# Will this change to a Trainium2 kernel pass its check?

The kernel runs 3 model parts in a row (pythia, gemma, granited) on the 8 cores of one Trainium2 chip. It is written with Tile and Bass and kept as a source tree under src/, which a build step joins into one file. The check builds it, runs it in the instruction-level simulator with the race detector on, and compares the outputs with a reference. The source before the change passes.

## The change

~~~diff
--- a/src/common/exchange.py
+++ b/src/common/exchange.py
@@ -77,10 +77,10 @@
                 self.cc.wait_inc(recv, arrivals(rank), acquire=[out])
         (end,) = ends
         self.exchange.sent.append((self, sent, end, source, key))
-    def to_pair(self, halves, mine):
+    def to_pair(self, halves, mine, key=None):
         self.send(lambda rank: [
             (peer, halves[:, rank % 2], mine) for peer in (rank & ~1, rank | 1)
-        ], DMA_ENGINES // 2, halves, mine, lambda rank: DMA_ENGINES)
+        ], DMA_ENGINES // 2, halves, mine, lambda rank: DMA_ENGINES, key)
     def take_own(self, out, source, parts, parts_of, key=None):
         self.send(lambda rank: [(rank, *part) for part in parts_of(rank)], 1, out, source, lambda rank: parts, key)
     def behind_arrival(self, reader):
--- a/src/gemma/layer.py
+++ b/src/gemma/layer.py
@@ -1,6 +1,7 @@
-from src.common.names import BF16, F32
+from src.common.names import BF16, F32, P
 from src.common.program import Layer
 from src.common.rows import RowLayout
+from src.gemma.config import NCH, TC
 from src.gemma.loads import all_loads
 from src.gemma.plan import SCRATCH, WINDOWS
 from src.gemma.tables import build_mask
@@ -28,5 +29,9 @@
     def build_early(self):
         self.open_window("pair")
         build_mask(self)
+        for name in ("ss_x", "r_x"):
+            self.t[name] = self.shelf("tables").tile(name, [P, NCH], F32)
         self.layout = RowLayout(self.nc, self.shelf("sums"), self.shelf("tables"), self.ident)
+    def place_tail(self):
+        self.tile("kv_mine", [P, NCH, 2, TC], BF16, "kv_mine")
 
--- a/src/gemma/plan.py
+++ b/src/gemma/plan.py
@@ -8,9 +8,9 @@
     "w_q": area(106.5, 9, "p_out", "g_k"),
     "w_o": area(115.5, 9, "p_out", "g_mid"),
     "rotary": area(124.5, 2, "p_out", "g_mid"),
-    "gain_row": area(152.5, 4.5, "p_out", "g_attn"),
+    "gain_row": area(152.5, 4.5, "p_out", "p_outb"),
     "gain_a": area(157, 4.5, "p_out", "g_k"),
-    "kv_all": area(161.5, 4, "p_out", "g_o"),
+    "kv_all": area(161.5, 4, "p_out", "g_mid"),
     "mask": area(165.5, 0.75, "p_out", "g_o"),
     "tables": area(166.25, 3.25, "p_out", "g_last"),
     "x_rows": area(169.5, 2.25, "p_out", "g_last"),
@@ -22,32 +22,32 @@
     "xT": area(57.5, 13.5, "g_attn", "g_k"),
     "qT": area(71, 2, "g_attn", "g_o"),
     "kT": area(73, 2, "g_attn", "g_o"),
-    "kv_mine": area(75, 2, "g_attn", "g_o"),
+    "kv_mine": area(55.5, 2, "p_tail", "g_o"),
     "h2T0": area(127.5, 4.5, "g_attn", "g_last"),
-    "h2T": area(132, 13.5, "g_attn", "r1e"),
+    "h2T": area(132, 13.5, "g_attn", "r1d"),
     "a_work": area(174.5, 14, "g_attn", "g_last"),
-    "q_work": area(193, 4, "g_attn", "g_o"),
-    "junk": area(147.5, 5, "g_attn", "g_j"),
+    "q_work": area(152.5, 4, "p_tail", "g_o"),
+    "junk": area(147.5, 5, "p_tail", "g_k"),
     "xT_first": area(188.5, 4.5, "p_out", "g_attn"),
     "small": area(198.5, 8.25, "g_attn", "r2e"),
     "w_gu1a": area(77.5, 15, "g_j", "r0e"),
     "w_gu1b": area(92.5, 4.5, "g_k", "r0e"),
     "w_gu1c": area(97, 7.5, "g_o", "r0e"),
-    "w_gu2a": area(57.5, 13.5, "g_o", "r1e"),
-    "w_gu2b": area(104.5, 10.5, "g_o", "r1e"),
-    "w_gu2c": area(147.5, 3, "g_o", "r1e"),
+    "w_gu2a": area(57.5, 13.5, "g_o", "r1d"),
+    "w_gu2b": area(104.5, 10.5, "g_o", "r1d"),
+    "w_gu2c": area(147.5, 3, "g_o", "r1d"),
     "act0": area(145.5, 1, "g_mid", "g_last"),
-    "act1": area(145.5, 1.5, "g_rows", "r1e"),
+    "act1": area(145.5, 1.5, "g_rows", "r1d"),
     "hid0": area(54.25, 2.25, "g_mid", "g_d3"),
     "hid1": area(47.5, 6.75, "g_rows", "r2e"),
-    "w_down00": area(150.5, 10.25, "g_o", "g_d0"),
+    "w_down00": area(150.5, 10.25, "g_mid", "g_d0"),
     "w_down01": area(115.5, 10.25, "g_late", "g_d1"),
     "w_down02": area(27, 10.25, "g_late", "g_d2"),
     "w_down03": area(37.25, 10.25, "g_last", "g_d3"),
     "w_down10": area(77.5, 10.25, "r1a", "r2e"),
-    "w_down11": area(57.5, 10.25, "r2a", "r2e"),
-    "w_down12": area(104.5, 10.25, "r2a", "r2e"),
-    "w_down13": area(132, 10.25, "r2a", "r2e"),
+    "w_down11": area(57.5, 10.25, "r1e", "r2e"),
+    "w_down12": area(104.5, 10.25, "r1e", "r2e"),
+    "w_down13": area(132, 10.25, "r1e", "r2e"),
     "recv0": area(188.5, 4.5, "g_last", "r0a"),
     "recv1": area(87.75, 4.5, "r1b", "r2e"),
     "recv2": area(92.25, 4.5, "r1b", "r2e"),
--- a/src/gemma/qkv.py
+++ b/src/gemma/qkv.py
@@ -33,7 +33,7 @@
     L.nc.scalar.activation(L.kv_mine[:, c], L.ps_kv[c][:], ACTF.Copy, scale=L.r_x[:, c : c + 1])
 def step_kvx(L, c):
     halves = L.kv_all[:, c].rearrange("p h m f -> p h (m f)")
-    L.pair.to_pair(halves, L.kv_mine[:, c].rearrange("p m f -> p (m f)"))
+    L.pair.to_pair(halves, L.kv_mine[:, c].rearrange("p m f -> p (m f)"), ("kv", c))
 def rotate(L, c, who, multiply):
     by = []
     for i, tag in enumerate(("by_cos", "by_sin")):
--- a/src/gemma/stage_attention.py
+++ b/src/gemma/stage_attention.py
@@ -16,28 +16,29 @@
     "rb": oproj.step_rb, "x1": oproj.step_x1, "yc": oproj.step_yc, "tz": oproj.step_tz, "rc": oproj.step_rc,
     "rd": oproj.step_rd, "h": oproj.step_h, "th2": oproj.step_th2, "he": oproj.step_he, "hx": oproj.step_hx,
     "w": up.step_w, "u": up.step_u, "g": up.step_g, "gm": up.step_gm,
-    "add_one_to_gains": add_one_to_gains, "take_x_rows": take_x_rows, "rows": lambda L: L.open_window("rows"),
+    "add_one_to_gains": add_one_to_gains, "xr": take_x_rows, "rows": lambda L: L.open_window("rows"),
 }
 STEPS = """
-sq0 rs0 rp0 kve0 kvx0 tx10 sq1 tx11 xe10 xe11 tx12 rs1
-xe12 rp1 k1 q0 v1 rq0 qa1 kve1 rk0 kvx1 take_x_rows rows sq2 tx20 tx21 xe20 tx22 enter_j q1 xe22 xe21 tq0 tk0 qe0 qa2 ke0
-rq1 s0 k2 th0 mm0 ex0 tx30 sq3 v2 pn0 rs2 xe30 rp2 tp0 tx31 q2 xe31 pe0 rs3 rk1 kve2 a0 tx32
-kvx2 me0 tq1 o00 qe1 o01 od00 o02 oc01 o03 od02 tk1 oc03 o04 ke1 o05 xe32 px00 rp3 o06 oc05 s1
-od06 o07 th1 od04 k3 oc07 mm1 px01 enter_k ex1 v3 pn1 rq2 qa3 kve3 kvx3 add_one_to_gains rk2 tq2 tp1 q3 pe1 qe2 tk2 a1
-ke2 rq3 me1 enter_o s2 o10 th2 o11 ap0 oc11 mm2 od10 ex2 tq3 o12 o13 ya0 od12 qe3 pn2 ts0 oc13 yg0 o14
-o15 ra0 tp2 rk3 rb0 oc15 o16 o17 warm5 px10 oc17 x10 pe2 tk3 od14 yc0 a2 od16 me2 tz0 ke3 px11 o20 rc0
-s3 rd0 od20 o21 o22 h0 oc21 o23 th3 o24 th20 mm3 o25 warm4 he0 od24 ex3 hx0 pn3 tp3 o26 pe3 od26 oc23
-o27 oc25 a3 oc27 warm4 ap1 me3 px21 o30 ya1 o31 oc31 ts1 o32 ra1 yg1 o33 rb1 od22 oc33 x11 px20 o34
-o35 od30 yc1 od32 tz1 px30 enter_mid w0 load_third rc1 rd1 h1 g0 oc35 th21 u0 he1 hx1 gm0 o36 od36 ap2 ya2 ts2 o37 ra2
-w1 rb2 oc37 od34 yg2 px31 x12 yc2 tz2 enter_late g1 u1 rc2 rd2 h2 gm1 w2 th22 g2 he2 hx2 u2 gm2 w3 g3 u3 gm3
-w4 g4 ap3 enter_last ya3 u4 gm4 ts3 ra3 yg3 rb3 x13 w5 g5 yc3 tz3 u5 gm5 rc3 rd3 h3 w6 g6 th23 he3 hx3 open_end u6 gm6
-early w7 g7 u7 gm7 w8 g8 u8 gm8
+rows tq0 qe0 rk0 tx10 xe10 tk0 ke0 tx11 s0 xe11 th0 tx12 mm0 xe12 ex0 xr0 xr1 xr2 pn0 tp0 pe0 k1 a0 me0
+o00 od00 o01 oc01 o02 od02 o03 oc03 px00 o04 od04 o05 oc05 o06 od06 o07 oc07 px01
+tx20 v1 xe20 kve1 kvx1 add_one_to_gains tx21 xe21 tx22 xe22 enter_j qa1 rs2 rp2 q1 sq3 rq1 k2 v2 xr3 kve2 kvx2 tx30 xe30 tx31 xe31
+rs3 rp3 rk1 tq1 qe1 tk1 ke1 ap0 ya0 yg0 s1 th1 tx32 xe32 enter_k mm1 ts0 ra0 rb0 ex1 qa2 x10 pn1 yc0 tp1 pe1 tz0
+rc0 rd0 a1 me1 q2 h0 rq2 th20 he0 hx0
+k3 rk2 tk2 ke2 tq2 qe2 o10 od10 o11 oc11 s2 th2 o12 od12 o13 oc13 px10 mm2 v3 ex2 kve3 kvx3 o14 od14 o15 oc15 pn2
+o16 od16 o17 oc17 px11 tp2 pe2 qa3 a2 me2 q3 rq3 enter_o o20 od20 o21 oc21 tq3 qe3 o22 od22 o23 oc23 px20 rk3
+o24 od24 o25 oc25 tk3 ke3 o26 od26 o27 oc27 px21 s3 th3 mm3 ex3 pn3
+enter_mid w0 load_third g0 tp3 pe3 u0 gm0 a3 me3 ap1 ya1 yg1 w1 g1 ts1 ra1 rb1 x11 u1 gm1 yc1 tz1 rc1 rd1 h1
+o30 od30 o31 oc31 o32 od32 o33 oc33 px30 th21 he1 hx1 o34 od34 o35 oc35 o36 od36 o37 oc37 px31 w2 g2 u2 gm2
+ap2 ya2 yg2 enter_late ts2 ra2 rb2 x12 w3 g3 yc2 tz2 rc2 rd2 h2 u3 gm3 th22 he2 hx2 w4 g4 u4 gm4 ap3 enter_last ya3 yg3
+ts3 ra3 rb3 x13 w5 g5 yc3 tz3 rc3 rd3 h3 u5 gm5 th23 he3 hx3 open_end w6 g6 u6 gm6 early w7 g7 u7 gm7 w8 g8 u8 gm8
 """
 def enter_j(L):
-    L.exchange.settle_key("x_rows")
+    for c in range(3):
+        L.exchange.settle_key(("x_rows", c))
     L.arena.enter("g_j")
     L.loads.until("gate_up10")
 def enter_k(L):
+    L.exchange.settle_key(("x_rows", 3))
     L.arena.enter("g_k")
     L.loads.until("gate_up11")
 def enter_o(L):
@@ -50,6 +51,8 @@
     for key in ("gate_up22", "w_down00"):
         L.loads.until(key)
 def enter_mid(L):
+    for c in range(NCH):
+        L.exchange.settle_key(("kv", c))
     L.arena.enter("g_mid")
     L.hid = {0: L.place("hid0", [P, MJ, 1, TC], BF16)}
 def enter_late(L):
@@ -68,11 +71,11 @@
 def first_steps(L, y0):
     L.x = y0
     step = lambda do: lambda *numbers: do(L, *numbers)
-    return {name: step(TABLE[name]) for name in ("tx", "xe", "k", "v", "qa")}
+    steps = {name: step(TABLE[name]) for name in "tx xe sq rs rp k v kve kvx qa q rq".split()}
+    return {**steps, "exp": lambda: L.nc.scalar.preload_act_table_set("exp_and_others")}
 def run(L, others):
     alloc_rows(L)
     L.qT = L.place("qT", [P, 2, NCH, TC], BF16)
     L.kT = L.place("kT", [P, 2, NCH, TC], BF16)
-    L.kv_mine = L.place("kv_mine", [P, NCH, 2, TC], BF16)
     run_script(STEPS, {**TABLE, **others, "open_end": open_first}, L, nc=L.nc)
 
--- a/src/gemma/tables.py
+++ b/src/gemma/tables.py
@@ -14,15 +14,12 @@
     L.gain_a = L.place("gain_a", [P, KD, TC], BF16)
     L.nc.vector.tensor_scalar(L.gain_a[:], raw[:].unsqueeze(2).to_broadcast([P, KD, TC]), 1.0, None, ALU.add)
 def alloc_rows(L):
-    L.ss_x = L.small("ss_x", [P, NCH], F32)
-    L.r_x = L.small("r_x", [P, NCH], F32)
     L.gains = L.small("gains", [P, 3, DS], F32)
     L.x1 = L.small("x1", [P, NCH, DS], F32)
 def add_one_to_gains(L):
     L.nc.gpsimd.tensor_scalar(L.gains[:], L.gains_raw[:], 1.0, None, ALU.add)
-def take_x_rows(L):
-    for c in range(NCH):
-        L.x.own_rows(L.pair, L.x_rows[:, c, :], c, DS, "x_rows")
+def take_x_rows(L, c):
+    L.x.own_rows(L.pair, L.x_rows[:, c, :], c, DS, ("x_rows", c))
 def rotary(L, i, c):
     return L.rotary[0][:, i, 0, :] if c == 0 else L.rotary[1][:, i, c - 1, :]
 
--- a/src/granited/stage_decoder.py
+++ b/src/granited/stage_decoder.py
@@ -14,13 +14,13 @@
 )
 ORDERS = (
     "kv q score r0b open0 L2 soft V20 turn mix r0c L1 tanh V21 M2 U30 U31 G3 V30 input out "
-    "r0d L9 V31 M3 U40 U41 G4 V40 V41 M4 gate_up silu r0e L5 U50 U51 G5 V50 V51 M5 down send ahead "
-    "next0 next1 next2 next3 U60",
-    "r1a L5 kv q score r1b W1 L3 O soft V60 turn mix r1c L2 tanh U61 G6 V61 M6 U70 U71 G7 out r1d L2 V70 V71 M7 U80 U81 G8 "
-    "gate_up silu r1e L4 V80 V81 M8 D10 D11 X10 down send ahead next0 next1 next2 next3 D20 D21 X20 D30 D31 X30",
-    "r2a open1 W1 L1 kv q score r2b W1 L1 soft D12 turn mix tanh D13 X11 D22 D23 X21 D32 D33 X31 r2c W1 L5 out "
-    "D14 D15 X12 D24 D25 X22 D34 D35 X32 D16 D17 X13 D26 D27 X23 r2d gate_up silu D36 D37 X33 S1 N1 F1 S2 N2 F2 "
-    "r2e down last S3 N3 F3 stores_behind Y1 Y2 Y3",
+    "r0d L9 V31 M3 U40 U41 G4 V40 V41 M4 gate_up silu r0e L5 U50 U51 G5 V50 V51 M5 U60 U61 G6 down send ahead "
+    "next0 next1 next2 next3 V60 V61 M6",
+    "r1a L5 kv q score r1b W1 L3 O soft U70 turn mix r1c L2 tanh U71 G7 V70 V71 M7 out r1d L2 U80 U81 G8 V80 V81 M8 "
+    "gate_up silu r1e L4 W1 D10 D11 X10 D20 D21 X20 D30 D31 X30 down send ahead next0 next1 next2 next3",
+    "r2a open1 W1 L1 kv q score r2b W1 L1 soft D12 turn mix tanh D13 X11 D22 D23 X21 D32 D33 X31 r2c L5 out "
+    "D14 D15 X12 D24 D25 X22 D34 D35 X32 r2d gate_up silu D16 D17 X13 D26 D27 X23 D36 D37 X33 S1 N1 F1 "
+    "r2e down last S2 N2 F2 S3 N3 F3 stores_behind Y1 Y2 Y3",
 )
 def begin(L, y):
     L.nc.scalar.preload_act_table_set(LN_EXP)
--- a/src/pythia/plan.py
+++ b/src/pythia/plan.py
@@ -18,16 +18,16 @@
     "mixt": area(185, 3, "p_attn", "p_outb"),
     "mix": area(188, 1.25, "p_attn", "p_up"),
     "tables": area(189.25, 3.75, "p_norm", "p_up"),
-    "small": area(193, 13.75, "p_norm", "p_outb"),
+    "small": area(193, 13.75, "p_norm", "p_tail"),
     "w_down0": area(0, 25, "p_up", "p_out"),
     "w_o0": area(25, 7.5, "p_up", "p_out"),
     "w_down1": area(32.5, 25, "p_up", "p_outb"),
     "w_o1": area(127.5, 7.5, "p_up", "p_outb"),
     "hid": area(142.5, 10, "p_up", "p_outb"),
-    "xbs": area(135, 5, "p_out", "p_outb"),
-    "xs": area(140, 2.5, "p_out", "p_outb"),
-    "got": area(57.5, 20, "p_out", "p_outb"),
-    "part": area(174.5, 7.5, "p_out", "p_outb"),
+    "xbs": area(135, 5, "p_out", "p_tail"),
+    "xs": area(140, 2.5, "p_out", "p_tail"),
+    "got": area(57.5, 20, "p_out", "p_tail"),
+    "part": area(174.5, 7.5, "p_out", "p_tail"),
     "warming": banks(7, 1, "p_norm"),
     "vectors": banks(0, 1, "p_norm"),
     "angles": banks(4, 1, "p_norm"),
@@ -38,7 +38,7 @@
     "scores": banks(0, 8, "p_attn", "p_up"),
     "mixed": banks(0, 3, "p_attn", "p_up"),
     "up": banks(0, 2, "p_up"),
-    "summed": banks(0, 8, "p_out", "p_outb"),
+    "summed": banks(0, 8, "p_out", "p_tail"),
 }
 SCORES, MIXED = (0, 1, 4, 4), (0, 0, 2, 2)
 SPLIT = D // 2
--- a/src/pythia/stage_out.py
+++ b/src/pythia/stage_out.py
@@ -7,7 +7,7 @@
 from src.pythia.plan import REGIONS, SPLIT
 SCRIPT = (
     "m0 s0 m1 s1 r0 g0 gain m2 s2 r1 g1 early m3 half s3 r2 g2 m4 load s4 r3 g3 m5 load s5 r4 g4 m6 s6 r5 g5 m7 s7 m8 s8 m9 s9 r6 g6 "
-    "tx00 tx01 xe00 xe01 tx02 xe02 k0 v0 qa0 r7 g7 r8 r9 g9"
+    "tail tx00 tx01 xe00 xe01 sq0 tx02 xe02 rs0 rp0 k0 v0 kve0 kvx0 sq1 exp qa0 q0 sq2 r7 g7 rq0 rs1 rp1 r8 r9 g9"
 )
 def load_residual(L):
     nc, ins = L.nc, L.ins
--- a/src/schedule.py
+++ b/src/schedule.py
@@ -10,7 +10,7 @@
 from src.pythia import stage_norm as pythia_norm
 from src.pythia import stage_out as pythia_out
 from src.pythia.plan import WINDOWS
-STAGES = "p_norm p_attn p_up p_out p_outb g_attn g_j g_k g_o g_mid g_late g_last g_d0 g_d1 g_d2 g_d3 g_rows".split()
+STAGES = "p_norm p_attn p_up p_out p_outb p_tail g_attn g_j g_k g_o g_mid g_late g_last g_d0 g_d1 g_d2 g_d3 g_rows".split()
 STAGES += [f"r{l}{part}" for l in range(3) for part in "abcde"]
 STAGES.insert(STAGES.index("r0b"), "r0s")
 SHARED = {
@@ -22,6 +22,9 @@
 def half(program, gemma):
     program.arena.enter("p_outb")
     gemma.loads.until("gate_up00")
+def tail(program, gemma):
+    program.arena.enter("p_tail")
+    gemma.place_tail()
 def run(program):
     enter = program.arena.enter
     pythia, gemma, granited = Layer(program, "pythia", WINDOWS), Gemma(program), Granited(program)
@@ -37,6 +40,7 @@
     pythia_out.run(pythia, {
         **gemma_attention.first_steps(gemma, pythia.y), "gain": lambda: spread_gain_a(gemma),
         "early": gemma.build_early, "half": lambda: half(program, gemma), "load": lambda: gemma.loads.some(1),
+        "tail": lambda: tail(program, gemma),
     })
     enter("g_attn")
     gemma_attention.run(gemma, {"early": lambda L: granited.load_early()})
~~~

## Review

The diff changes the bytes or the stages of many areas in src/gemma/plan.py, such as kv_mine, q_work, junk and w_down00. Which areas and stages does the unchanged plan hold, and which PSUM banks does the Gemma layer place beside them?

~~~text
$ cat -n src/gemma/plan.py | sed -n '1,80p'
1	from src.common.arena import area, banks
2	from src.common.exchange import Spec
3	from src.common.names import CORES, P
4	from src.gemma.config import DS, NCH, TC
5	AREAS = {
6	    "w_k": area(97.5, 4.5, "p_out", "g_k"),
7	    "w_v": area(102, 4.5, "p_out", "g_k"),
8	    "w_q": area(106.5, 9, "p_out", "g_k"),
9	    "w_o": area(115.5, 9, "p_out", "g_mid"),
10	    "rotary": area(124.5, 2, "p_out", "g_mid"),
11	    "gain_row": area(152.5, 4.5, "p_out", "g_attn"),
12	    "gain_a": area(157, 4.5, "p_out", "g_k"),
13	    "kv_all": area(161.5, 4, "p_out", "g_o"),
14	    "mask": area(165.5, 0.75, "p_out", "g_o"),
15	    "tables": area(166.25, 3.25, "p_out", "g_last"),
16	    "x_rows": area(169.5, 2.25, "p_out", "g_last"),
17	    "sums": area(171.75, 2.75, "p_out", "r2e"),
18	    "w_gu0a": area(0, 9, "p_outb", "r0c"),
19	    "w_gu0b": area(9, 9, "p_outb", "r0c"),
20	    "w_gu0c": area(18, 9, "p_outb", "r0c"),
21	    "part_o": area(45, 9, "g_attn", "g_late"),
22	    "xT": area(57.5, 13.5, "g_attn", "g_k"),
23	    "qT": area(71, 2, "g_attn", "g_o"),
24	    "kT": area(73, 2, "g_attn", "g_o"),
25	    "kv_mine": area(75, 2, "g_attn", "g_o"),
26	    "h2T0": area(127.5, 4.5, "g_attn", "g_last"),
27	    "h2T": area(132, 13.5, "g_attn", "r1e"),
28	    "a_work": area(174.5, 14, "g_attn", "g_last"),
29	    "q_work": area(193, 4, "g_attn", "g_o"),
30	    "junk": area(147.5, 5, "g_attn", "g_j"),
31	    "xT_first": area(188.5, 4.5, "p_out", "g_attn"),
32	    "small": area(198.5, 8.25, "g_attn", "r2e"),
33	    "w_gu1a": area(77.5, 15, "g_j", "r0e"),
34	    "w_gu1b": area(92.5, 4.5, "g_k", "r0e"),
35	    "w_gu1c": area(97, 7.5, "g_o", "r0e"),
36	    "w_gu2a": area(57.5, 13.5, "g_o", "r1e"),
37	    "w_gu2b": area(104.5, 10.5, "g_o", "r1e"),
38	    "w_gu2c": area(147.5, 3, "g_o", "r1e"),
39	    "act0": area(145.5, 1, "g_mid", "g_last"),
40	    "act1": area(145.5, 1.5, "g_rows", "r1e"),
41	    "hid0": area(54.25, 2.25, "g_mid", "g_d3"),
42	    "hid1": area(47.5, 6.75, "g_rows", "r2e"),
43	    "w_down00": area(150.5, 10.25, "g_o", "g_d0"),
44	    "w_down01": area(115.5, 10.25, "g_late", "g_d1"),
45	    "w_down02": area(27, 10.25, "g_late", "g_d2"),
46	    "w_down03": area(37.25, 10.25, "g_last", "g_d3"),
47	    "w_down10": area(77.5, 10.25, "r1a", "r2e"),
48	    "w_down11": area(57.5, 10.25, "r2a", "r2e"),
49	    "w_down12": area(104.5, 10.25, "r2a", "r2e"),
50	    "w_down13": area(132, 10.25, "r2a", "r2e"),
51	    "recv0": area(188.5, 4.5, "g_last", "r0a"),
52	    "recv1": area(87.75, 4.5, "r1b", "r2e"),
53	    "recv2": area(92.25, 4.5, "r1b", "r2e"),
54	    "recv3": area(96.75, 4.5, "r1b", "r2e"),
55	    "part0": area(193, 4.5, "g_d0", "r0a"),
56	    "part1": area(193, 4.5, "r1e", "r2e"),
57	    "o_mine": area(174.5, 2.25, "g_d0", "r2e"),
58	    "work": area(176.75, 3.5, "g_d0", "r2e"),
59	    "rows1": area(43, 4.5, "r2a", "r2e"),
60	    "rows2": area(161.5, 4.5, "r2a", "r2e"),
61	    "rows3": area(188.5, 4.5, "r2a", "r2e"),
62	    "acc": banks(0, 4, "p_out", "g_last"),
63	    "turned": banks(4, 2, "p_out", "g_last"),
64	    "short": banks(6, 2, "p_out", "g_last"),
65	    "acc_beside": banks(0, 2, "g_d0", "r2e"),
66	    "turned_beside": banks(2, 1, "g_d0", "r2e"),
67	    "short_beside": banks(3, 1, "g_d0", "r2e"),
68	}
69	for c in range(NCH):
70	    AREAS[f"recv_o{c}"] = area(27 + 4.5 * c, 4.5, "g_attn", "g_mid" if c < NCH - 1 else "g_late")
71	GATE_UP = (
72	    ((0, 6, "w_gu0a"), (6, 12, "w_gu0b"), (12, 18, "w_gu0c")),
73	    ((0, 10, "w_gu1a"), (10, 13, "w_gu1b"), (13, 18, "w_gu1c")),
74	    ((0, 9, "w_gu2a"), (9, 16, "w_gu2b"), (16, 18, "w_gu2c")),
75	)
76	SCRATCH = {
77	    "junk": {"junk": 1}, "q_work": {"by_cos": 1, "by_sin": 1, "rotated": 4},
78	    "a_work": {
79	        "s": 2, "prob": 2, "probT": 2, "mix_mine": 2, "yg": 2, "junk_y": 1, "h2": 1, "h2_left": 1, "x1t": 3,
80	        "neg_max": 3, "sums": 3, "inv": 3, "st": 4, "su": 4, "r1": 4, "r2": 4,
~~~

The plan's listing gives start and end stages, for example kv_mine at 75 from g_attn to g_o and w_down00 at 150.5 from g_o; acc, turned and short fill banks 0 to 7 in Gemma. Hazards to decide: overlap at the end stage, the settling of x_rows and kv sends, lost orders of steps, and matching waits on received o parts. The diff reorders STEPS, so which functions in oproj.py do its o, ap, ya and ts steps call?

~~~text
$ cat -n src/gemma/oproj.py | sed -n '1,80p'
1	from src.common.exchange import GATHER
2	from src.common.names import ALU, BF16, CORES, F32, P
3	from src.common.norms import inverse_root_pool, mean_plus_eps, square_sum
4	from src.common.pe import accumulate, product, transposes
5	from src.common.rows import ROWS
6	from src.gemma.config import D, DS, EPS
7	def step_o(L, c, b):
8	    ps = L.ps_y[c, b] = L.acc([P, DS])
9	    accumulate(L.nc, ps[:], [
10	        (L.mix_mine[c][:, half, :], L.w_o[half][:, b * DS : (b + 1) * DS]) for half in range(2)
11	    ])
12	def o_part(L, c):
13	    if c not in L.part_o:
14	        L.exchange.settle_key(("part_o", c - 2))
15	        L.part_o[c] = L.place("part_o", [P, CORES, DS], BF16, bufs=2)
16	    return L.part_o[c]
17	def step_od(L, c, b):
18	    L.nc.vector.tensor_copy(o_part(L, c)[:, b, :], L.ps_y[c, b][:])
19	def step_oc(L, c, b):
20	    L.nc.scalar.copy(o_part(L, c)[:, b, :], L.ps_y[c, b][:])
21	def step_px(L, c, half):
22	    blocks = slice(4 * half, 4 * half + 4)
23	    L.layout.scatter(L.rows, L.t[f"recv_o{c}"][:, blocks, :], L.part_o[c][:, blocks, :], ("part_o", c))
24	def row_sum(L, sums):
25	    total = L.turned([P, 1], F32)
26	    L.layout.row_sums(total, sums)
27	    return total
28	def row_mean(L, r, total):
29	    mean_plus_eps(L.nc, r[:], total[:], D, EPS)
30	def power(L, r):
31	    inverse_root_pool(L.nc, r[:], r[:], L.consts.columns[-0.5][:])
32	def step_ap(L, c):
33	    L.ps_sum[c] = L.short([P, DS])
34	    L.layout.add_parts(L.ps_sum[c], L.t[f"recv_o{c}"])
35	def step_ya(L, c):
36	    L.st_mine[0, c] = L.scratch("st", [P, 1], F32)
37	    junk = L.scratch("junk_y", [P, DS], BF16)
38	    square_sum(L.nc, junk[:], L.ps_sum[c][:], L.st_mine[0, c][:])
39	def step_yg(L, c):
40	    L.yg[c] = L.scratch("yg", [P, DS], F32)
41	    L.nc.vector.tensor_tensor(L.yg[c][:], L.ps_sum[c][:], L.gains[:, 0, :], ALU.mult)
42	def step_ts(L, c):
43	    L.total[0, c] = row_sum(L, L.st_mine[0, c])
44	def step_ra(L, c):
45	    L.r1[c] = L.scratch("r1", [P, 1], F32)
46	    row_mean(L, L.r1[c], L.total[0, c])
47	def step_rb(L, c):
48	    power(L, L.r1[c])
49	def step_x1(L, c):
50	    L.nc.vector.scalar_tensor_tensor(
51	        L.x1[:, c, :], L.yg[c][:], L.r1[c][:], L.x_rows[:, c, :], ALU.mult, ALU.add
52	    )
53	def step_yc(L, c):
54	    L.st_mine[1, c] = L.scratch("su", [P, 1], F32)
55	    junk = L.scratch("junk_y", [P, DS], BF16)
56	    square_sum(L.nc, junk[:], L.x1[:, c, :], L.st_mine[1, c][:])
57	def step_tz(L, c):
58	    L.total[1, c] = row_sum(L, L.st_mine[1, c])
59	def step_rc(L, c):
60	    L.r2[c] = L.scratch("r2", [P, 1], F32)
61	    row_mean(L, L.r2[c], L.total[1, c])
62	def step_rd(L, c):
63	    power(L, L.r2[c])
64	def step_h(L, c):
65	    L.h2[c] = L.scratch("h2", [P, DS], BF16)
66	    L.nc.vector.scalar_tensor_tensor(
67	        L.h2[c][:], L.x1[:, c, :], L.r2[c][:], L.gains[:, 1, :], ALU.mult, ALU.mult
68	    )
69	    L.h2_left[c] = L.scratch("h2_left", [P, 2, CORES, ROWS], BF16)
70	    left = L.h2[c][:, 2 * P :].rearrange("p (m o f) -> p m o f", m=2, o=1)
71	    own = L.layout.own_block[:].rearrange("p (m b f) -> p m b f", m=1, f=1)
72	    shape = [P, 2, CORES, ROWS]
73	    L.nc.vector.tensor_tensor(
74	        L.h2_left[c][:], left.to_broadcast(shape), own.to_broadcast(shape), ALU.mult
75	    )
76	def step_th2(L, c):
77	    tp = L.ps_h[c] = L.turned([P, 2, P])
78	    transposes(L.nc, [(tp[:, j, :], L.h2[c][:, j * P : (j + 1) * P]) for j in range(2)], L.ident[:])
79	    left = L.ps_left[c] = L.short([P, 2, ROWS])
80	    for m in range(2):
~~~

Lines 24-46 show that step_ap takes a short tile that step_ya and step_yg read, and that step_ts puts a row sum into a turned tile which step_ra reads; lines 51 and 67 use x_rows and the gains. The plan gives turned and short two banks each. What do the script's remaining entries and enter functions in stage_attention.py do, and in which order did the unchanged STEPS put them?

~~~text
$ cat -n src/gemma/stage_attention.py | sed -n '1,80p'
1	from src.common.names import BF16, P
2	from src.common.order import run_script
3	from src.gemma import attention, oproj, qkv
4	from src.gemma import stage_up as up
5	from src.gemma.config import MJ, NCH, TC
6	from src.gemma.stage_down import open_first
7	from src.gemma.tables import add_one_to_gains, alloc_rows, take_x_rows
8	TABLE = {
9	    "sq": qkv.step_sq, "rs": qkv.step_rs, "rp": qkv.step_rp, "tx": qkv.step_tx, "xe": qkv.step_xe, "k": qkv.step_k,
10	    "v": qkv.step_v, "kve": qkv.step_kve, "kvx": qkv.step_kvx, "rk": qkv.step_rk, "qa": qkv.step_qa,
11	    "q": qkv.step_q, "rq": qkv.step_rq, "tk": qkv.step_tk, "tq": qkv.step_tq, "ke": qkv.step_ke, "qe": qkv.step_qe,
12	    "s": attention.step_s, "th": attention.step_th, "mm": attention.step_mm, "ex": attention.step_ex,
13	    "pn": attention.step_pn, "tp": attention.step_tp, "pe": attention.step_pe, "a": attention.step_a,
14	    "me": attention.step_me, "o": oproj.step_o, "od": oproj.step_od, "oc": oproj.step_oc, "px": oproj.step_px,
15	    "ap": oproj.step_ap, "ya": oproj.step_ya, "yg": oproj.step_yg, "ts": oproj.step_ts, "ra": oproj.step_ra,
16	    "rb": oproj.step_rb, "x1": oproj.step_x1, "yc": oproj.step_yc, "tz": oproj.step_tz, "rc": oproj.step_rc,
17	    "rd": oproj.step_rd, "h": oproj.step_h, "th2": oproj.step_th2, "he": oproj.step_he, "hx": oproj.step_hx,
18	    "w": up.step_w, "u": up.step_u, "g": up.step_g, "gm": up.step_gm,
19	    "add_one_to_gains": add_one_to_gains, "take_x_rows": take_x_rows, "rows": lambda L: L.open_window("rows"),
20	}
21	STEPS = """
22	sq0 rs0 rp0 kve0 kvx0 tx10 sq1 tx11 xe10 xe11 tx12 rs1
23	xe12 rp1 k1 q0 v1 rq0 qa1 kve1 rk0 kvx1 take_x_rows rows sq2 tx20 tx21 xe20 tx22 enter_j q1 xe22 xe21 tq0 tk0 qe0 qa2 ke0
24	rq1 s0 k2 th0 mm0 ex0 tx30 sq3 v2 pn0 rs2 xe30 rp2 tp0 tx31 q2 xe31 pe0 rs3 rk1 kve2 a0 tx32
25	kvx2 me0 tq1 o00 qe1 o01 od00 o02 oc01 o03 od02 tk1 oc03 o04 ke1 o05 xe32 px00 rp3 o06 oc05 s1
26	od06 o07 th1 od04 k3 oc07 mm1 px01 enter_k ex1 v3 pn1 rq2 qa3 kve3 kvx3 add_one_to_gains rk2 tq2 tp1 q3 pe1 qe2 tk2 a1
27	ke2 rq3 me1 enter_o s2 o10 th2 o11 ap0 oc11 mm2 od10 ex2 tq3 o12 o13 ya0 od12 qe3 pn2 ts0 oc13 yg0 o14
28	o15 ra0 tp2 rk3 rb0 oc15 o16 o17 warm5 px10 oc17 x10 pe2 tk3 od14 yc0 a2 od16 me2 tz0 ke3 px11 o20 rc0
29	s3 rd0 od20 o21 o22 h0 oc21 o23 th3 o24 th20 mm3 o25 warm4 he0 od24 ex3 hx0 pn3 tp3 o26 pe3 od26 oc23
30	o27 oc25 a3 oc27 warm4 ap1 me3 px21 o30 ya1 o31 oc31 ts1 o32 ra1 yg1 o33 rb1 od22 oc33 x11 px20 o34
31	o35 od30 yc1 od32 tz1 px30 enter_mid w0 load_third rc1 rd1 h1 g0 oc35 th21 u0 he1 hx1 gm0 o36 od36 ap2 ya2 ts2 o37 ra2
32	w1 rb2 oc37 od34 yg2 px31 x12 yc2 tz2 enter_late g1 u1 rc2 rd2 h2 gm1 w2 th22 g2 he2 hx2 u2 gm2 w3 g3 u3 gm3
33	w4 g4 ap3 enter_last ya3 u4 gm4 ts3 ra3 yg3 rb3 x13 w5 g5 yc3 tz3 u5 gm5 rc3 rd3 h3 w6 g6 th23 he3 hx3 open_end u6 gm6
34	early w7 g7 u7 gm7 w8 g8 u8 gm8
35	"""
36	def enter_j(L):
37	    L.exchange.settle_key("x_rows")
38	    L.arena.enter("g_j")
39	    L.loads.until("gate_up10")
40	def enter_k(L):
41	    L.arena.enter("g_k")
42	    L.loads.until("gate_up11")
43	def enter_o(L):
44	    L.arena.enter("g_o")
45	    for key in ("gate_up12", "gate_up20"):
46	        L.loads.until(key)
47	def load_third(L):
48	    section = L.loads.until("gate_up21")
49	    L.stream.hold_section(section, L.h2_arrived, "leave the DMA engines to the exchanges of the first chunk")
50	    for key in ("gate_up22", "w_down00"):
51	        L.loads.until(key)
52	def enter_mid(L):
53	    L.arena.enter("g_mid")
54	    L.hid = {0: L.place("hid0", [P, MJ, 1, TC], BF16)}
55	def enter_late(L):
56	    L.arena.enter("g_late")
57	    for key in ("w_down01", "w_down02"):
58	        L.loads.until(key)
59	def enter_last(L):
60	    for c in (2, 3):
61	        L.exchange.settle_key(("part_o", c))
62	    L.arena.enter("g_last")
63	    L.loads.until("w_down03")
64	TABLE.update({
65	    "warm": lambda L, n: L.consts.warm_up(L.acc([P, 512]), n), "enter_j": enter_j, "enter_k": enter_k, "enter_o": enter_o, "enter_mid": enter_mid, "load_third": load_third, "enter_late": enter_late,
66	    "enter_last": enter_last,
67	})
68	def first_steps(L, y0):
69	    L.x = y0
70	    step = lambda do: lambda *numbers: do(L, *numbers)
71	    return {name: step(TABLE[name]) for name in ("tx", "xe", "k", "v", "qa")}
72	def run(L, others):
73	    alloc_rows(L)
74	    L.qT = L.place("qT", [P, 2, NCH, TC], BF16)
75	    L.kT = L.place("kT", [P, 2, NCH, TC], BF16)
76	    L.kv_mine = L.place("kv_mine", [P, NCH, 2, TC], BF16)
77	    run_script(STEPS, {**TABLE, **others, "open_end": open_first}, L, nc=L.nc)
~~~

The oproj.py listing shows the c-2 settling of part_o at line 14 and the scratch tiles. The diff also keys the sends in step_kvx and moves the sq, rs, rp, kve, kvx, q and rq steps of column 0 into the tail of Pythia. Which pools and engines do the steps of src/gemma/qkv.py use?

~~~text
$ cat -n src/gemma/qkv.py | sed -n '1,80p'
1	from src.common.attention import rotate as turn
2	from src.common.names import ACTF, ALU, BF16, F32, P
3	from src.common.norms import inverse_root_pool, mean_plus_eps, square_sum
4	from src.common.pe import accumulate, transposes
5	from src.gemma.config import D, EPS, KD, TC
6	from src.gemma.tables import rotary
7	def step_sq(L, c):
8	    junk = L.scratch("junk", [P, D], BF16)
9	    square_sum(L.nc, junk[:], L.x.tiles[c][:, 0:D], L.ss_x[:, c : c + 1])
10	def step_rs(L, c):
11	    mean_plus_eps(L.nc, L.r_x[:, c : c + 1], L.ss_x[:, c : c + 1], D, EPS)
12	def step_rp(L, c):
13	    r = L.r_x[:, c : c + 1]
14	    inverse_root_pool(L.nc, r, r, L.consts.columns[-0.5][:])
15	def step_tx(L, c, g):
16	    tp = L.ps_x[c, g] = L.turned([P, 6, TC])
17	    x = L.x.tiles[c][:, 0:D].rearrange("t (p k) -> t k p", k=KD)
18	    transposes(L.nc, [(tp[:, i, :], x[:, 6 * g + i, :]) for i in range(6)], L.ident[:])
19	def step_xe(L, c, g):
20	    if c not in L.xT:
21	        L.xT[c] = L.place("xT", [P, KD, TC], BF16, bufs=3) if c else L.place("xT_first", [P, KD, TC], BF16)
22	    ks = slice(6 * g, 6 * g + 6)
23	    L.nc.vector.tensor_tensor(L.xT[c][:, ks, :], L.ps_x[c, g][:], L.gain_a[:, ks, :], ALU.mult)
24	def project(L, ps, c, w, first=0, end=KD):
25	    pairs = [(L.xT[c][:, k, :], w[k]) for k in range(first, end)]
26	    accumulate(L.nc, ps, pairs, start=(first == 0), stop=(end == KD))
27	def step_k(L, c):
28	    L.ps_kv[c] = L.acc([P, 2, P])
29	    project(L, L.ps_kv[c][:, 0, :], c, L.w_k)
30	def step_v(L, c):
31	    project(L, L.ps_kv[c][:, 1, :], c, L.w_v)
32	def step_kve(L, c):
33	    L.nc.scalar.activation(L.kv_mine[:, c], L.ps_kv[c][:], ACTF.Copy, scale=L.r_x[:, c : c + 1])
34	def step_kvx(L, c):
35	    halves = L.kv_all[:, c].rearrange("p h m f -> p h (m f)")
36	    L.pair.to_pair(halves, L.kv_mine[:, c].rearrange("p m f -> p (m f)"))
37	def rotate(L, c, who, multiply):
38	    by = []
39	    for i, tag in enumerate(("by_cos", "by_sin")):
40	        by.append(L.scratch(tag, [P, 2, P], F32))
41	        multiply(by[i][:], rotary(L, i, c).unsqueeze(1).to_broadcast([P, 2, P]))
42	    rot = L.rotated[who, c] = L.scratch("rotated", [P, 2, P], BF16)
43	    turn(L.nc, *([t[:, half] for half in range(2)] for t in (rot, *by)))
44	def step_rk(L, c):
45	    rotate(L, c, "k", lambda out, table: L.nc.vector.tensor_tensor(
46	        out, L.kv_all[:, c, :, 0, :], table, ALU.mult))
47	def step_qa(L, c):
48	    L.ps_q[c] = L.acc([P, 2, P])
49	    project(L, L.ps_q[c][:], c, L.w_q, end=KD // 2)
50	def step_q(L, c):
51	    project(L, L.ps_q[c][:], c, L.w_q, first=KD // 2)
52	def step_rq(L, c):
53	    rotate(L, c, "q", lambda out, table: L.nc.vector.scalar_tensor_tensor(
54	        out, L.ps_q[c][:], L.r_x[:, c : c + 1], table, ALU.mult, ALU.mult))
55	def transpose_rotated(L, c, who):
56	    tp = L.ps_rot[who, c] = L.turned([P, 2, TC])
57	    transposes(L.nc, [(tp[:, half, :], L.rotated[who, c][:, half, :]) for half in range(2)], L.ident[:])
58	def step_tk(L, c):
59	    transpose_rotated(L, c, "k")
60	def step_tq(L, c):
61	    transpose_rotated(L, c, "q")
62	def step_ke(L, c):
63	    L.nc.vector.tensor_copy(L.kT[:, :, c, :], L.ps_rot["k", c][:])
64	def step_qe(L, c):
65	    L.nc.scalar.copy(L.qT[:, :, c, :], L.ps_rot["q", c][:])
~~~

qkv.py gives acc tiles to step_k and step_qa, turned tiles to tx, tq and tk, q_work scratch to rk and rq, and junk scratch to sq; the old scripts and enter functions are now seen. Slots of acc, turned and short may jam under the new order. Which pools and which earlier columns do the s, th, mm, ex, tp and a steps named in TABLE use in src/gemma/attention.py?

~~~text
$ cat -n src/gemma/attention.py | sed -n '1,70p'
1	from src.common.attention import exponentials, inverse_sums
2	from src.common.names import ACTF, ALU, BF16, F32, P
3	from src.common.pe import accumulate, transposes
4	from src.gemma.config import CAP, QSCALE, TC
5	def window(c):
6	    return slice(2 - min(c, 2), 3)
7	def step_s(L, c):
8	    b = window(c)
9	    n = 3 - b.start
10	    ps = L.ps_s[c] = L.short([P, 3, TC])
11	    accumulate(L.nc, ps[:, b, :], [
12	        (L.qT[:, half, c, :], L.kT[:, half, c + 1 - n : c + 1, :]) for half in range(2)
13	    ])
14	def step_th(L, c):
15	    b = window(c)
16	    s = L.s[c] = L.scratch("s", [P, 3, TC], F32)
17	    L.nc.scalar.activation(s[:, b, :], L.ps_s[c][:, b, :], ACTF.Tanh, scale=QSCALE / CAP)
18	def step_mm(L, c):
19	    b = window(c)
20	    s = L.s[c]
21	    neg_max = L.neg_max[c] = L.scratch("neg_max", [P, 1], F32)
22	    L.nc.vector.tensor_tensor_reduce(
23	        out=s[:, b, :], in0=s[:, b, :], in1=L.mask[:, b, :], scale=-CAP, scalar=1e9,
24	        op0=ALU.add, op1=ALU.min, accum_out=neg_max[:],
25	    )
26	def step_ex(L, c):
27	    b = window(c)
28	    prob = L.prob[c] = L.scratch("prob", [P, 3, TC], BF16)
29	    total = L.sums[c] = L.scratch("sums", [P, 1], F32)
30	    exponentials(L.nc, prob[:, b, :], L.s[c][:, b, :], L.neg_max[c][:], total[:], scale=-1.0)
31	def step_pn(L, c):
32	    b = window(c)
33	    prob = L.prob[c]
34	    inv = L.scratch("inv", [P, 1], F32)
35	    inverse_sums(L.nc, inv[:], L.sums[c][:])
36	    L.nc.vector.tensor_scalar(prob[:, b, :], prob[:, b, :], inv[:], None, ALU.mult)
37	def step_tp(L, c):
38	    tp = L.ps_p[c] = L.turned([P, 3, TC])
39	    transposes(L.nc, [(tp[:, b, :], L.prob[c][:, b, :]) for b in range(window(c).start, 3)], L.ident[:])
40	def step_pe(L, c):
41	    b = window(c)
42	    L.probT[c] = L.scratch("probT", [P, 3, TC], BF16)
43	    L.nc.scalar.copy(L.probT[c][:, b, :], L.ps_p[c][:, b, :])
44	def step_a(L, c):
45	    n = 3 - window(c).start
46	    ps = L.ps_o[c] = L.short([P, 2, TC])
47	    for half in range(2):
48	        accumulate(L.nc, ps[:, half, :], [
49	            (L.kv_all[:, c - b, half, 1, :], L.probT[c][:, 2 - b, :]) for b in range(n)
50	        ])
51	def step_me(L, c):
52	    L.mix_mine[c] = L.scratch("mix_mine", [P, 2, TC], BF16)
53	    L.nc.scalar.copy(L.mix_mine[c][:], L.ps_o[c][:])
~~~

The diff puts tail, sq0, sq1, q0 and rq0 into the SCRIPT of src/pythia/stage_out.py, so more steps of Gemma now stand beside Pythia's last sums. Which Pythia tiles and banks do the m steps use, and in which order does the unchanged SCRIPT put the m, s, r and g steps?

~~~text
$ cat -n src/pythia/stage_out.py | sed -n '1,80p'
1	import concourse.bass as bass
2	from src.common.columns import Columns
3	from src.common.handover import Output
4	from src.common.names import ALU, BF16, CORES, F32, P
5	from src.common.pe import accumulate
6	from src.pythia.config import D, HW, MIX_TILES, NT
7	from src.pythia.plan import REGIONS, SPLIT
8	SCRIPT = (
9	    "m0 s0 m1 s1 r0 g0 gain m2 s2 r1 g1 early m3 half s3 r2 g2 m4 load s4 r3 g3 m5 load s5 r4 g4 m6 s6 r5 g5 m7 s7 m8 s8 m9 s9 r6 g6 "
10	    "tx00 tx01 xe00 xe01 tx02 xe02 k0 v0 qa0 r7 g7 r8 r9 g9"
11	)
12	def load_residual(L):
13	    nc, ins = L.nc, L.ins
14	    pid = L.program.rank_on("sync")
15	    x = ins["x"][:, :].rearrange("(t p) f -> p t f", p=P)
16	    xs = L.tile("xs", [P, NT, HW], BF16, "xs")
17	    bs = L.small("bs", [P, 2, HW], BF16)
18	    xbs = L.tile("xbs", [P, NT, HW], F32, "xbs")
19	    bias = L.small("bias_s", [P, HW], F32)
20	    for tiles in (slice(0, NT - 1), slice(NT - 1, NT)):
21	        for _, f0, split in [region for region in REGIONS if region[0] == tiles.start]:
22	            c, at = sum(split), f0 // CORES
23	            cols = bass.ds(pid * c + f0, c)
24	            L.stream.load(nc.sync, xs[:, tiles, at : at + c], x[:, tiles, cols])
25	            for n, name in enumerate(("b_o", "b_down")):
26	                L.stream.load(nc.sync, bs[:, n, at : at + c], ins[name][cols].partition_broadcast(P))
27	        nc.gpsimd.tensor_tensor(out=bias[:], in0=bs[:, 0, :], in1=bs[:, 1, :], op=ALU.add)
28	        for t in range(NT)[tiles]:
29	            nc.gpsimd.tensor_tensor(out=xbs[:, t, :], in0=xs[:, t, :], in1=bias[:], op=ALU.add)
30	def begin(L):
31	    L.y = Output.place(L, [f"y0{i}" for i in range(NT)], [P, D])
32	    L.open_window("out_window", *L.y.tiles)
33	    L.columns = Columns(L, L.out_window, REGIONS, L.got, L.xbs, L.y, late=3, by_all=2)
34	    L.next_bank = 2
35	def run(L, others):
36	    L.columns.run(SCRIPT, lambda chunk: chunk_matmuls(L, chunk), others)
37	def chunk_matmuls(L, chunk):
38	    r = chunk.region
39	    tok, half = slice(r.i * P, (r.i + 1) * P), r.f0 // SPLIT
40	    part, w_o, w_down = chunk.place_part(), L.w_o[half], L.w_down[half]
41	    w = max(w for w in range(1, 513) if chunk.width % w == 0)
42	    for f in range(0, chunk.width, w):
43	        ps = L.bank("summed", (P, w), n=L.next_bank % 8)
44	        L.next_bank += 1
45	        of = lambda rows: chunk.of_weight(rows, half * SPLIT, f, w)
46	        pairs = [(L.mixt[0 : r1 - r0, j, tok], of(w_o[0 : r1 - r0, j, :])) for j, (r0, r1) in enumerate(MIX_TILES)]
47	        pairs += [(hid[:, m_, tok], of(w_down[m])) for m, (hid, m_) in enumerate(L.hid)]
48	        accumulate(L.nc, ps[:], pairs)
49	        L.nc.scalar.copy(part[:, f : f + w], ps[:])
~~~

The diff adds a p_tail stage and a tail function to src/schedule.py, and the opening line of its SHARED table is in the hunk's context. Which areas does SHARED let overlap, and in which order are the arenas entered?

~~~text
$ cat -n src/schedule.py | sed -n '1,75p'
1	from src.common.arena import area
2	from src.common.program import Layer
3	from src.gemma import stage_attention as gemma_attention
4	from src.gemma import stage_down as gemma_down
5	from src.gemma.layer import Gemma
6	from src.gemma.tables import spread_gain_a
7	from src.granited import stage_decoder as decoder
8	from src.granited.layer import Granited
9	from src.pythia import stage_attention as pythia_attention
10	from src.pythia import stage_norm as pythia_norm
11	from src.pythia import stage_out as pythia_out
12	from src.pythia.plan import WINDOWS
13	STAGES = "p_norm p_attn p_up p_out p_outb g_attn g_j g_k g_o g_mid g_late g_last g_d0 g_d1 g_d2 g_d3 g_rows".split()
14	STAGES += [f"r{l}{part}" for l in range(3) for part in "abcde"]
15	STAGES.insert(STAGES.index("r0b"), "r0s")
16	SHARED = {
17	    "consts": area(206.75, 1, "p_norm", "r2e"),
18	    "y1": area(161.5, 4.5, "g_last", "r0a"),
19	}
20	for i in range(4):
21	    SHARED[f"y0{i}"] = area(77.5 + 5 * i, 5, "p_out", "g_attn" if i < 3 else "g_j")
22	def half(program, gemma):
23	    program.arena.enter("p_outb")
24	    gemma.loads.until("gate_up00")
25	def run(program):
26	    enter = program.arena.enter
27	    pythia, gemma, granited = Layer(program, "pythia", WINDOWS), Gemma(program), Granited(program)
28	    pythia_norm.run(pythia)
29	    enter("p_attn")
30	    pythia_attention.run(pythia)
31	    enter("p_up")
32	    pythia_attention.run_up(pythia)
33	    enter("p_out")
34	    pythia_out.load_residual(pythia)
35	    gemma.load_early()
36	    pythia_out.begin(pythia)
37	    pythia_out.run(pythia, {
38	        **gemma_attention.first_steps(gemma, pythia.y), "gain": lambda: spread_gain_a(gemma),
39	        "early": gemma.build_early, "half": lambda: half(program, gemma), "load": lambda: gemma.loads.some(1),
40	    })
41	    enter("g_attn")
42	    gemma_attention.run(gemma, {"early": lambda L: granited.load_early()})
43	    enter("g_d0")
44	    gemma_down.begin(gemma)
45	    granited.build_early()
46	    decoder.run(granited, gemma_down.Beside(gemma))
~~~

SHARED ends y00 to y02 at g_attn, and stage_out.py line 9 now precedes the moved steps. The acc hazard weighs most: new STEPS puts k1 before o00 to o07 but v1 and kve1 after them, and k3 before o10 to o13 with v3 later, on four banks. Where is acc built in src, and does the placement name a fixed ring or a pool?

~~~text
$ grep -rnE '\bacc\b|def (banks|bank|scratch|shelf|place|rotate|tile|small)\b|tile_pool|bufs=' src
src/pythia/qkv.py:4:def bank(L, at):
src/gemma/layer.py:16:    def scratch(self, tag, shape, dtype):
src/gemma/layer.py:19:    def acc(self, shape):
src/gemma/layer.py:20:        return self.ring("acc" + self.beside, shape, F32)
src/gemma/plan.py:62:    "acc": banks(0, 4, "p_out", "g_last"),
src/gemma/stage_attention.py:65:    "warm": lambda L, n: L.consts.warm_up(L.acc([P, 512]), n), "enter_j": enter_j, "enter_k": enter_k, "enter_o": enter_o, "enter_mid": enter_mid, "load_third": load_third, "enter_late": enter_late,
src/gemma/stage_down.py:14:        L.part[c, b // 2] = L.pieces, L.place(f"part{min(c, 1)}", [P, 2, DS], BF16, bufs=PARTS)
src/gemma/stage_down.py:15:    ps = L.acc([P, DS])
src/gemma/stage_down.py:27:    L.st_mine[2, c] = L.shelf("work").tile("ss2", [P, 1], F32, bufs=2)
src/gemma/stage_down.py:28:    squares = L.shelf("work").tile("squares", [P, DS], BF16, bufs=2)
src/gemma/stage_down.py:30:    L.y2[c] = L.shelf("work").tile("y2", [P, DS], F32, bufs=2)
src/gemma/stage_down.py:34:    r3 = L.shelf("work").tile("r3", [P, 1], F32, bufs=2)
src/gemma/stage_down.py:73:    def place(self):
src/gemma/qkv.py:21:        L.xT[c] = L.place("xT", [P, KD, TC], BF16, bufs=3) if c else L.place("xT_first", [P, KD, TC], BF16)
src/gemma/qkv.py:28:    L.ps_kv[c] = L.acc([P, 2, P])
src/gemma/qkv.py:37:def rotate(L, c, who, multiply):
src/gemma/qkv.py:48:    L.ps_q[c] = L.acc([P, 2, P])
src/gemma/stage_up.py:13:        L.ps_u[late, j, m] = L.acc([P, CHUNKS[late], TC])
src/gemma/stage_up.py:18:    L.act[late, j] = L.place(f"act{late}", [P, CHUNKS[late], TC], BF16, bufs=ACT_BUFS[late])
src/gemma/oproj.py:8:    ps = L.ps_y[c, b] = L.acc([P, DS])
src/gemma/oproj.py:15:        L.part_o[c] = L.place("part_o", [P, CORES, DS], BF16, bufs=2)
src/common/handover.py:8:    def place(cls, layer, names, shape):
src/common/arena.py:20:def banks(start, count, first, last=None):
src/common/arena.py:47:        self._sb = self.tc.tile_pool(name="arena", bufs=1)
src/common/arena.py:48:        self._ps = self.tc.tile_pool(name="banks", bufs=1, space=bass.MemoryType.PSUM)
src/common/arena.py:57:    def tile(self, owner, name, shape, dtype, at, bufs):
src/common/arena.py:64:        return pool.tile(list(shape), dtype, name=place, tag=place, bufs=bufs, offset=a.start + at)
src/common/arena.py:68:    def place(self, area, shape, dtype, at=0, bufs=1):
src/common/arena.py:71:    def bank(self, area, shape=(P, 512), dtype=F32, n=0):
src/common/arena.py:75:    def shelf(self, area):
src/common/arena.py:83:    def tile(self, name, shape, dtype, bufs=1, align=32):
src/common/attention.py:2:def rotate(nc, out, by_cos, by_sin):
src/common/program.py:41:    def tile(self, name, shape, dtype, area=None, at=0):
src/common/program.py:44:    def small(self, name, shape, dtype, bufs=1, align=32):
src/build.py:181:    def place(name):
src/granited/residual.py:15:        self.x = L.small("resid", [128, 64], F32, bufs=2)
src/granited/residual.py:22:        x = L.small("resid", [128, 64], F32, bufs=2)
~~~

The acc hazard stays open until its allocator is read. The diff also places ss_x and r_x on the tables shelf and places kv_mine with a new call in src/gemma/layer.py. How does this layer build its pools, windows, shelves and pair exchange?

~~~text
$ cat -n src/gemma/layer.py | sed -n '1,40p'
1	from src.common.names import BF16, F32
2	from src.common.program import Layer
3	from src.common.rows import RowLayout
4	from src.gemma.loads import all_loads
5	from src.gemma.plan import SCRATCH, WINDOWS
6	from src.gemma.tables import build_mask
7	class Gemma(Layer):
8	    def __init__(self, program):
9	        super().__init__(program, "gemma", WINDOWS)
10	        self.rotary, self.beside = [], ""
11	        for name in (
12	            "xT ps_x ps_kv ps_q rotated ps_rot ps_s s neg_max sums prob ps_p probT ps_o mix_mine ps_y "
13	            "part_o ps_sum yg st_mine total r1 r2 h2 h2_left ps_h ps_left x1t x1t_ready ps_u act w_gu w_down part ps_y2 y2"
14	        ).split():
15	            setattr(self, name, {})
16	    def scratch(self, tag, shape, dtype):
17	        ((area, bufs),) = ((area, tags[tag]) for area, tags in SCRATCH.items() if tag in tags)
18	        return self.shelf(area).tile(tag, shape, dtype, bufs)
19	    def acc(self, shape):
20	        return self.ring("acc" + self.beside, shape, F32)
21	    def turned(self, shape, dtype=BF16):
22	        return self.ring("turned" + self.beside, shape, dtype)
23	    def short(self, shape):
24	        return self.ring("short" + self.beside, shape, F32)
25	    def load_early(self):
26	        self.loads = self.stream.follow("gemma", all_loads(self))
27	        self.loads.until("gains")
28	    def build_early(self):
29	        self.open_window("pair")
30	        build_mask(self)
31	        self.layout = RowLayout(self.nc, self.shelf("sums"), self.shelf("tables"), self.ident)
~~~

layer.py lines 19-24 build acc, turned and short with ring calls; how the ring releases an old tile is not shown yet. What do the tile, small and window functions of src/common/program.py, of which the grep printed lines 41 and 44, do?

~~~text
$ cat -n src/common/program.py | sed -n '20,85p'
20	        if engine not in self.ranks:
21	            self.ranks[engine] = getattr(self.nc, engine).partition_id()
22	        return self.ranks[engine]
23	    def inputs(self, layer):
24	        return {k[len(layer) + 1 :]: v for k, v in self.ins.items() if k.startswith(layer + "_")}
25	class Layer(Places):
26	    def __init__(self, program, owner, windows):
27	        super().__init__(program.arena, owner)
28	        self.program, self.tc, self.nc, self.windows = program, program.tc, program.nc, windows
29	        self.ins, self.out = program.inputs(owner), program.outs[owner]
30	        self.exchange, self.stream, self.consts = program.exchange, program.stream, program.consts
31	        self.ident = program.consts.ident
32	        self.t = {}
33	    def __getattr__(self, name):
34	        if name in self.__dict__.get("t", ()):
35	            return self.t[name]
36	        raise AttributeError(name)
37	    def load_early(self):
38	        pass
39	    def build_early(self):
40	        pass
41	    def tile(self, name, shape, dtype, area=None, at=0):
42	        self.t[name] = self.place(area, shape, dtype, at) if area else self.small(name, shape, dtype)
43	        return self.t[name]
44	    def small(self, name, shape, dtype, bufs=1, align=32):
45	        return self.shelf("small").tile(name, shape, dtype, bufs, align)
46	    def open_window(self, name, *others):
47	        spec = self.windows[name]
48	        for buffer, (area, shape) in spec.buffers.items():
49	            self.t[buffer] = self.shelf(area).tile(buffer, shape, BF16, align=DMA_ALIGN)
50	        tiles = [*(self.t[buffer] for buffer in spec.buffers), *others]
51	        setattr(self, name, self.exchange.open(f"{self.owner}_{name}", tiles, spec.slots, spec.counted))
~~~

The grep points to src/common/arena.py lines 47-83 as the place where tiles and banks come from. How does the arena place a tile, and is the last stage of an area inclusive?

~~~text
$ cat -n src/common/arena.py | sed -n '18,97p'
18	def area(start_kb, size_kb, first, last=None):
19	    return Area(int(start_kb * KB), int(size_kb * KB), first, last or first)
20	def banks(start, count, first, last=None):
21	    return Area(start * BANK, count * BANK, first, last or first, banks=True)
22	class Arena:
23	    def __init__(self, tc, stages, plans):
24	        self.tc, self.order = tc, {stage: n for n, stage in enumerate(stages)}
25	        self.areas = {(owner, name): a for owner, plan in plans.items() for name, a in plan.items()}
26	        self.now, self.stage = 0, stages[0]
27	        self.check()
28	    def check(self):
29	        for who, a in self.areas.items():
30	            assert a.start + a.size <= (PSUM_BYTES if a.banks else SBUF_BYTES), f"area {who} ends too high"
31	        sbuf = {who: a for who, a in self.areas.items() if not a.banks}
32	        for (x, a), (y, b) in combinations(sbuf.items(), 2):
33	            together = self.order[a.first] <= self.order[b.last] and self.order[b.first] <= self.order[a.last]
34	            assert not (together and a.meets(b)), (
35	                f"areas {x} and {y} are live together and share bytes; free then: "
36	                + str(self.free(max(a.first, b.first, key=self.order.get)))
37	            )
38	    def free(self, stage):
39	        n, at, gaps = self.order[stage], 0, []
40	        live = [a for a in self.areas.values() if not a.banks and self.order[a.first] <= n <= self.order[a.last]]
41	        for a in sorted(live) + [Area(SBUF_BYTES, 0, stage, stage)]:
42	            if a.start > at:
43	                gaps.append((at / KB, (a.start - at) / KB))
44	            at = max(at, a.start + a.size)
45	        return gaps
46	    def __enter__(self):
47	        self._sb = self.tc.tile_pool(name="arena", bufs=1)
48	        self._ps = self.tc.tile_pool(name="banks", bufs=1, space=bass.MemoryType.PSUM)
49	        self.sb, self.ps = self._sb.__enter__(), self._ps.__enter__()
50	        return self
51	    def __exit__(self, *args):
52	        self._ps.__exit__(*args)
53	        self._sb.__exit__(*args)
54	    def enter(self, stage):
55	        assert self.order[stage] >= self.now, stage
56	        self.now, self.stage = self.order[stage], stage
57	    def tile(self, owner, name, shape, dtype, at, bufs):
58	        a = self.areas[owner, name]
59	        assert self.order[a.first] <= self.now <= self.order[a.last], f"{owner}'s area {name} is not live"
60	        slot = -(-size_of(shape, dtype) // BANK) * BANK if a.banks else size_of(shape, dtype)
61	        assert at + bufs * slot <= a.size, f"{owner}'s area {name} is too small"
62	        place = f"{owner}_{name}_{at}"
63	        pool = self.ps if a.banks else self.sb
64	        return pool.tile(list(shape), dtype, name=place, tag=place, bufs=bufs, offset=a.start + at)
65	class Places:
66	    def __init__(self, arena, owner):
67	        self.arena, self.owner, self.shelves = arena, owner, {}
68	    def place(self, area, shape, dtype, at=0, bufs=1):
69	        assert at % 32 == 0, (area, at)
70	        return self.arena.tile(self.owner, area, shape, dtype, at, bufs)
71	    def bank(self, area, shape=(P, 512), dtype=F32, n=0):
72	        return self.arena.tile(self.owner, area, shape, dtype, n * BANK, 1)
73	    def ring(self, area, shape, dtype=F32):
74	        return self.arena.tile(self.owner, area, shape, dtype, 0, self.arena.areas[self.owner, area].size // BANK)
75	    def shelf(self, area):
76	        if area not in self.shelves:
77	            self.shelves[area] = Shelf(self, area)
78	        return self.shelves[area]
79	class Shelf:
80	    def __init__(self, places, area):
81	        self.places, self.area, self.end, self.names = places, area, 0, {}
82	        self.start = places.arena.areas[places.owner, area].start
83	    def tile(self, name, shape, dtype, bufs=1, align=32):
84	        if name not in self.names:
85	            at = -(-(self.start + self.end) // align) * align - self.start
86	            room = -(-size_of(shape, dtype) // 32) * 32
87	            self.names[name], self.end = (at, room, bufs), at + room * bufs
88	        at, room, count = self.names[name]
89	        assert size_of(shape, dtype) <= room and bufs == count, f"{name} had {room} bytes, {count} times"
90	        return self.places.place(self.area, shape, dtype, at, bufs)
~~~

arena.py line 33 treats the last stage as included, and line 64 asks one pool for any buffer of a tag, but slot choice was not shown; the old STEPS already kept ps_q[2] alive over o00 to o07, ten acc tiles with k3. The diff interleaves xr0 to xr3 with keyed kvx sends on one pair window: how does src/common/exchange.py assign semaphores and settle keys?

~~~text
$ cat -n src/common/exchange.py | sed -n '20,99p'
20	        self.tc, self.nc = tc, tc.nc
21	        self.sent = []
22	        self.seen = []
23	        self.windows = 0
24	    def open(self, name, buffers, slots, counted=False):
25	        self.windows += 1
26	        return Window(self, name, buffers, slots, counted)
27	    def settle(self, left=0):
28	        while len(self.sent) > left:
29	            self.wait_sent(0)
30	    def settle_key(self, key):
31	        for i in reversed(range(len(self.sent))):
32	            if self.sent[i][4] == key:
33	                self.wait_sent(i)
34	    def wait_sent(self, i):
35	        window, slot, n, source, _ = self.sent.pop(i)
36	        window.cc.wait_inc(slot, n, acquire_for_writing=[source], block_collective=True)
37	        window.free_sent.append(slot)
38	class Window:
39	    def __init__(self, exchange, name, buffers, slots, counted):
40	        self.exchange, self.counted = exchange, counted
41	        every = [b[:] for b in buffers]
42	        sems = RING if exchange.windows == 1 else slots
43	        with exchange.tc.collective(replica_groups=GROUP, sems=sems, shared_outs=every, stream=name) as cc:
44	            cc.wait_entry_barrier(synchronizes=every)
45	        self.cc, self.free, self.free_sent = cc, list(cc.sems)[-slots:], []
46	    def slot(self):
47	        return self.free.pop(0)
48	    def sent_slot(self):
49	        if not self.counted:
50	            return None
51	        self.exchange.settle(IN_FLIGHT - 1)
52	        return self.free_sent.pop() if self.free_sent else self.slot()
53	    def gather(self, out, in_, pattern, key=None, **sizes):
54	        self._broadcast("repeat", out, in_, pattern, key, sizes)
55	    def scatter(self, out, in_, pattern, key=None, **sizes):
56	        self._broadcast("rearrange", out, in_, pattern, key, sizes)
57	    def _broadcast(self, form, out, in_, pattern, key, sizes):
58	        sent, recv = self.sent_slot(), self.slot()
59	        inc = self.cc.remote_dma_broadcast_einops(
60	            out, in_, remote_sem=recv, local_sem=sent, sizes=sizes or None, **{form: pattern}
61	        )
62	        self.exchange.seen.append(self.cc.wait_inc(recv, inc, acquire=[out]).ins)
63	        if self.counted:
64	            n = self.exchange.nc.gpsimd.remote_dma_broadcast_local_sem_inc
65	            self.exchange.sent.append((self, sent, n, in_, key))
66	        else:
67	            self.exchange.seen.append(self.cc.last_trigger.ins)
68	    def send(self, moves_of, engines, out, source, arrivals, key=None):
69	        sent, recv = self.sent_slot(), self.slot()
70	        ends = set()
71	        for arm in self.exchange.tc.SwitchCoreId([ENG.Pool], n=128):
72	            rank = arm.logical % CORES
73	            moves = moves_of(rank)
74	            self.cc.remote_dma_fused(transfers_to(arm, moves, recv.sem, engines), local_sem=sent)
75	            ends.add(len(moves) * engines)
76	            if arrivals(rank):
77	                self.cc.wait_inc(recv, arrivals(rank), acquire=[out])
78	        (end,) = ends
79	        self.exchange.sent.append((self, sent, end, source, key))
80	    def to_pair(self, halves, mine):
81	        self.send(lambda rank: [
82	            (peer, halves[:, rank % 2], mine) for peer in (rank & ~1, rank | 1)
83	        ], DMA_ENGINES // 2, halves, mine, lambda rank: DMA_ENGINES)
84	    def take_own(self, out, source, parts, parts_of, key=None):
85	        self.send(lambda rank: [(rank, *part) for part in parts_of(rank)], 1, out, source, lambda rank: parts, key)
86	    def behind_arrival(self, reader):
87	        for signal in self.cc.barrier_signals:
88	            no_dep(self.exchange.tc, reader.ins, signal, "the arrival comes after the entry barrier")
89	def transfers_to(arm, moves, sem, engines):
90	    me = arm.pa.phys
91	    first = arm.logical - arm.logical % CORES
92	    routed = []
93	    for rank, dst, src in moves:
94	        phys = logical_to_physical_core_id(first + rank, arm.node_id_4 & 1, trn_type="TRN2")
95	        routed.append((bin(get_dma_mask_from_physical(me, phys)).count("1"), rank, phys, dst, src))
96	    taken, transfers = 0, []
97	    for _, _, phys, dst, src in sorted(routed, key=lambda r: r[:2]):
98	        free = get_dma_mask_from_physical(me, phys) & ~taken
99	        mask = sum(1 << e for e in [e for e in range(DMA_ENGINES) if free >> e & 1][:engines])
~~~

exchange.py lines 30-37, 46-59 and 69-79: every send pops its own receive slot, and a sent slot is reused only after wait_sent; settle_key waits for every send of a key. That closes the xr and kvx interleaving. Two points stay open: how the pool picks a slot, and the room in the tables shelf. Does the changed kernel pass the check?

## Verdict

1. The change moves further steps of column 0 of Gemma into Pythia's tail, reorders STEPS, splits x_rows sends and shifts areas.
2. Bytes: arena.py 33 includes the last stage. kv_mine (55.5 to 57.5) ends at g_o; hid0 (54.25 to 56.5) starts at g_mid, and enter_mid first settles the kv keys (exchange.py 30-36). y00 to y02 end at g_attn, y03 at g_j; xr0 to xr2 are settled before g_j, xr3 before g_k. The last V80, V81 and M8 precede r1e, where w_down11 to w_down13 begin.
3. Semaphores: exchange.py 58 and 69 pop a fresh receive slot for each send, and sent slots return only at line 37, so kvx and xr increments cannot meet.
4. Gains: add_one_to_gains stands before yg0, which reads gains (oproj.py 41).
5. The heaviest risk is acc: k1 stays live over o00 to o07, and k3 over o10 to o13, with four banks. The old STEPS kept ps_q[2] from qa2 to rq2 over o00 to o07 and passed, so slots are likely taken as they come free; each o tile is copied out soon. The pool code was not read, so this stays open but light.
6. Short and turned tiles are consumed before a third is needed in the new order.
7. Open: room in the tables shelf for ss_x and r_x, and completion of x tile 2 before sq2; both likely hold.

Forecast: passes.

## The check

~~~text
tile_stack_pythia_gemma_granited.py: 50 modules, 2503 lines
Relative error of output 0 in the simulator: 3.907e-03
Relative error of output 1 in the simulator: 6.517e-03
Relative error of output 2 in the simulator: 7.707e-03
1 passed
~~~

## What the pass rests on

The kernel passed, so the settles by key and the order of steps held. exchange.py line 36 acquires the source for writing; removing the new settle of key x_rows, 3 in enter_k could leave y03 read by a DMA while w_gu1b is loaded. Where does lib/concourse/tile.py name acquire_for_writing, local_sem and block_collective?

~~~text
$ grep -rnE 'acquire_for_writing|local_sem|block_collective' lib/concourse/tile.py
(library or docs, not printed)
~~~

The settle in enter_k matters only if no automatic settle comes first, through line 51 of exchange.py. What are IN_FLIGHT and the counted flags of the windows, and who else settles keys or all sends in src?

~~~text
$ grep -rnE 'IN_FLIGHT|Spec|settle|counted' src
src/pythia/plan.py:3:from src.common.exchange import Spec
src/pythia/plan.py:47:WINDOWS = {"out_window": Spec({"got": ("got", [P, NT, D])}, Columns.arrivals(REGIONS))}
src/gemma/plan.py:2:from src.common.exchange import Spec
src/gemma/plan.py:84:    "pair": Spec({
src/gemma/plan.py:87:    }, arrivals=2 * NCH, counted=True),
src/gemma/plan.py:88:    "rows": Spec({
src/gemma/plan.py:92:    }, arrivals=3 * NCH, counted=True),
src/gemma/plan.py:93:    "end0": Spec({"recv0": ("recv0", [P, CORES, DS])}, 5, counted=True),
src/gemma/plan.py:94:    "end1": Spec({f"recv{c}": (f"recv{c}", [P, CORES, DS]) for c in range(1, NCH)}, 12, counted=True),
src/gemma/stage_attention.py:37:        L.exchange.settle_key(("x_rows", c))
src/gemma/stage_attention.py:41:    L.exchange.settle_key(("x_rows", 3))
src/gemma/stage_attention.py:55:        L.exchange.settle_key(("kv", c))
src/gemma/stage_attention.py:64:        L.exchange.settle_key(("part_o", c))
src/gemma/stage_down.py:13:        L.exchange.settle_key(("part", L.pieces - PARTS))
src/gemma/stage_down.py:55:    L.exchange.settle()
src/gemma/stage_down.py:57:def settle_parts(L):
src/gemma/stage_down.py:59:        L.exchange.settle_key(("part", piece + 1))
src/gemma/stage_down.py:70:            "F": step(finish), "Y": step(store), "P": step(settle_parts), "O": step(lambda L: L.open_window("end1")),
src/gemma/oproj.py:14:        L.exchange.settle_key(("part_o", c - 2))
src/gemma/oproj.py:83:    L.exchange.settle_key(("x1t", c - 3))
src/common/exchange.py:9:IN_FLIGHT = 6
src/common/exchange.py:11:class Spec(NamedTuple):
src/common/exchange.py:14:    counted: bool = False
src/common/exchange.py:17:        return self.arrivals + (IN_FLIGHT if self.counted else 0)
src/common/exchange.py:24:    def open(self, name, buffers, slots, counted=False):
src/common/exchange.py:26:        return Window(self, name, buffers, slots, counted)
src/common/exchange.py:27:    def settle(self, left=0):
src/common/exchange.py:30:    def settle_key(self, key):
src/common/exchange.py:39:    def __init__(self, exchange, name, buffers, slots, counted):
src/common/exchange.py:40:        self.exchange, self.counted = exchange, counted
src/common/exchange.py:49:        if not self.counted:
src/common/exchange.py:51:        self.exchange.settle(IN_FLIGHT - 1)
src/common/exchange.py:63:        if self.counted:
src/common/program.py:51:        setattr(self, name, self.exchange.open(f"{self.owner}_{name}", tiles, spec.slots, spec.counted))
src/granited/layer.py:20:        self.exchange.settle_key(tag)
src/granited/plan.py:2:from src.common.exchange import Spec
src/granited/plan.py:51:    "gathers0": Spec(dict(gathered(0, "mix xm hid xa")), 11, counted=True),
src/granited/plan.py:52:    "gathers1": Spec(dict(gathered(1, "last")), 4, counted=True),
src/granited/stage_decoder.py:66:    L.exchange.settle()
~~~

The grep shows IN_FLIGHT at 6. Seven sends come before enter_j (kvx0, xr0 to xr2, px00, px01, kvx1), so line 51 of exchange.py settles kvx0 and none of the x_rows sends. The grep before it pointed to lib/concourse/tile.py lines 733-789, where buffers read by a send are named for writers. What do those lines say of a buffer named in acquire_for_writing, and of a wait with block_collective=True?

~~~text
$ cat -n lib/concourse/tile.py | sed -n '730,808p'
(library or docs, not printed)
~~~

The grep over lib/concourse/tile.py also named the docstring of the collective's class, from line 607 on, and that of the broadcast near 971. Does a send without a later wait leave its source free for writers, or is the missing wait reported?

~~~text
$ cat -n lib/concourse/tile.py | sed -n '961,1015p'
(library or docs, not printed)
~~~

lib/concourse/tile.py lines 742-753 say of a buffer named in acquire_for_writing, one that peers or this core's local_sem sends read, that of this core's later accesses to it only the writes wait; that with block_collective=True the marker executes as a Pool wait, behind which the same collective's later operations stay on the Pool queue until the count is reached; and that a wait which executes need not name a buffer. Line 971 did not say whether a missing wait is reported. With the source no longer named, does the detector find a load over bytes that a send still reads?

The changed kernel settles x_rows keys 0 to 2 before g_j and key 3 before g_k, and kv keys before g_mid. What these settles give to later writers is the source named in wait_sent, src/common/exchange.py line 36. Without that name Pool still waits for the count, but nothing is acquired for later writes of the source. The gate_up10 load over y00 to y02 should then likely be unordered with the x_rows sends that read them, and other reused send sources likewise.

~~~diff
--- a/src/common/exchange.py
+++ b/src/common/exchange.py
@@ -33,7 +33,7 @@
                 self.wait_sent(i)
     def wait_sent(self, i):
         window, slot, n, source, _ = self.sent.pop(i)
-        window.cc.wait_inc(slot, n, acquire_for_writing=[source], block_collective=True)
+        window.cc.wait_inc(slot, n, block_collective=True)
         window.free_sent.append(slot)
 class Window:
     def __init__(self, exchange, name, buffers, slots, counted):
~~~

The build should succeed and the race detector should stop the run with a data race (RaceCondition) between a send's DMA read of its source and a later write of the same SBUF bytes, likely a gate_up load over y00 to y02.

~~~text
tile_stack_pythia_gemma_granited.py: 50 modules, 2503 lines
E   concourse.bass_interp.WorkerRaceCondition: Worker process crashed during simulation: 1 (exit code 1), 3 (exit code 1), 4 (exit code 1), 7 (exit code 1), 8 (exit code 1)
E   Worker 1 raised bass_rust.RaceCondition: Single-core race (core 0)
E   WRITE(gemma_w_gu1a_0_3784) without proper synchronization with prior op READ(shared_y00_0_1403) that updates collective_2_88 to 8, but this WRITE only waited on collective_2_88 >= 0. The prior op reads the source of core 0's remote-DMA group 23 and is complete once direction 0 of the group's 8 has arrived (directions are numbered from 0, transfer by transfer: first the read_sems of a transfer's sources on other cores, then the write_sems of its destinations; a group in which some transfer has neither has one more direction, which never arrives): it has arrived; core 0 semaphore 123: arrival value 1, this WRITE is ordered after 0 (semaphore values counted in increments since the start of the program). Both are SDMA packets (numbered per (queue, engine) ring, over the whole run, in the order their producers registered them): prior is packets on hostgen queue block 1 (after this core's REBASE #1) engines 0,1,2,3,4,5,6,7 (#23 on engine 0); current is packets on HWDGE queue of SP (qSPDynamicHW) engines 0,1,2,3,4,5,6,7,8,9,10,11,12,13,14,15 (#117 on engine 0): different DMA queues, and
E   Prior Instruction I-2611 :  PL RemoteDMAHostgenTriggerAnt wait:S[monotonic_254]>=R[Pool_monotonic_254_cnt] out=[dt.bfloat16@gemma_x_rows_0_1643_set:[[1152, 16], [1, 288]], dt.bfloat16@gemma_x_rows_0_1643_set+18432:[[1152, 16], [1, 288]], dt.bfloat16@gemma_x_rows_0_1643_set+36864:[[1152, 16], [1, 288]], dt.bfloat16@gemma_x_rows_0_1643_set+55296:[[1152, 16], [1, 288]], dt.bfloat16@gemma_x_rows_0_1643_set+73728:[[1152, 16], [1, 288]], dt.bfloat16@gemma_x_rows_0_1643_set+92160:[[1152, 16], [1, 288]], dt.bfloat16@gemma_x_rows_0_1643_set+110592:[[1152, 16], [1, 288]], dt.bfloat16@gemma_x_rows_0_1643_set+129024:[[1152, 16], [1, 288]]] in=[dt.bfloat16@shared_y00_0_1403_set:[[2560, 16], [1, 288]], dt.bfloat16@shared_y00_0_1403_set+288:[[2560, 16], [1, 288]], dt.bfloat16@shared_y00_0_1403_set+576:[[2560, 16], [1, 288]], dt.bfloat16@shared_y00_0_1403_set+864:[[2560, 16], [1, 288]], dt.bfloat16@shared_y00_0_1403_set+1152:[[2560, 16], [1, 288]], dt.bfloat16@shared_y00_0_1403_set+1440:[[2560, 16], [1, 288]], dt.bfloat16@shared_y00_0_1403_set+1728:[[2560, 16], [1, 288]], dt.bfloat16@shared_y00_
E   Current Instruction I-3787 :  SP DMACopy wait:S[PE_88]>=1266 out=[dt.bfloat16@gemma_w_gu1a_0_3784_set:[[7680, 128], [1536, 5], [1, 384]]] in=[dt.bfloat16@gemma_w_gate_set+384:[[1152, 128], [331776, 5], [1, 384]]] queue=qSPDynamicHW mode=Copy oob_is_err=True cce_op=AluOpType.bypass single_packet=False ant_dge_precooked=True  update:S[lane2]+=16 layer=timed_kernel/enter_j
E   Prior READ AP: PhysicalAccessPattern(ap=[[2560, 16], [1, 288]], offset=0, dtype=dt.bfloat16, dynamic_ap_info=None, memref='shared_y00_0_1403', memsetref='shared_y00_0_1403_set', shape_register=None, bass_ap=None)
E   Current WRITE AP: PhysicalAccessPattern(ap=[[7680, 128], [1536, 5], [1, 384]], offset=0, dtype=dt.bfloat16, dynamic_ap_info=None, memref='gemma_w_gu1a_0_3784', memsetref='gemma_w_gu1a_0_3784_set', shape_register=None, bass_ap=None)
E   Shadow view of prior READ:1960
E   Shadow view of current WRITE:2063
E   Prior Instruction Traceback:
E     File "test_sim_stack_pythia_gemma_granited.py", line 1161, in test_tile_stack_pythia_gemma_granited
E       _rtest()
E     File "test_sim_stack_pythia_gemma_granited.py", line 867, in test_tile_stack_pythia_gemma_granited
E       _ret = tile_stack_pythia_gemma_granited_kernel(tc, ins, outs)
E     File "src/main.py:15, in tile_stack_pythia_gemma_granited_kernel
E       schedule__run(program)
E     File "src/schedule.py:46, in schedule__run
E       gemma_stage_attention__run(gemma, {"early": lambda L: granited.load_early()})
E     File "src/gemma/stage_attention.py:80, in gemma_stage_attention__run
E       common_order__run_script(gemma_stage_attention__STEPS, {**gemma_stage_attention__TABLE, **others, "open_end": gemma_stage_down__open_first}, L, nc=L.nc)
E     File "src/common/order.py:13, in common_order__run_script
E       table[name](*args, *numbers)
E     File "src/gemma/tables.py:22, in gemma_tables__take_x_rows
E       L.x.own_rows(L.pair, L.x_rows[:, c, :], c, gemma_config__DS, ("x_rows", c))
E     File "src/common/handover.py:15, in own_rows
E       window.take_own(out, x[:, 0 : common_names__CORES * width], common_names__CORES, lambda rank: [
E     File "src/common/exchange.py:85, in take_own
E       self.send(lambda rank: [(rank, *part) for part in parts_of(rank)], 1, out, source, lambda rank: parts, key)
E     File "src/common/exchange.py:74, in send
E       self.cc.remote_dma_fused(common_exchange__transfers_to(arm, moves, recv.sem, engines), local_sem=sent)
E     File "concourse/tile.py", line 1191, in remote_dma_fused
E     File "concourse/bass.py", line 778, in checked
E   Current Instruction Traceback:
E     File "test_sim_stack_pythia_gemma_granited.py", line 1161, in test_tile_stack_pythia_gemma_granited
E       _rtest()
E     File "test_sim_stack_pythia_gemma_granited.py", line 867, in test_tile_stack_pythia_gemma_granited
E       _ret = tile_stack_pythia_gemma_granited_kernel(tc, ins, outs)
E     File "src/main.py:15, in tile_stack_pythia_gemma_granited_kernel
...
E     File "src/common/stream.py:49, in issue
E       sp.dma_start(out=out, in_=in_).then_inc(lane, 16)
E   caused by RuntimeError: in instruction I-3787: OpDebugInfo(OpDebugInfoData { op_name: None, tensorizer_id: None, filename: Some("tile_stack_pythia_gemma_granited.py"), lineno: Some(323), bass_funcname: Some("common_stream__Section.issue"), kernel_name: Some("test_tile_stack_pythia_gemma_granited:timed_kernel/enter_j"), 
E   (The other workers' errors are in this exception's `raised`, and on stderr.)
1 failed
~~~

## Why

The changed kernel passed. In src/gemma/stage_attention.py, enter_j settles x_rows keys 0 to 2 before it loads gate_up10 into w_gu1a, which takes the bytes of y00 to y02; wait_sent in src/common/exchange.py names each send's source in acquire_for_writing. With that name removed for every send, the build went through and worker 1 reported a RaceCondition: the w_gu1a load on the SP queue wrote without proper synchronization with the x_rows send's read of y00. The runs do not isolate the per-column keys, the kv settles before g_mid or the slot choice in acc. In these runs, reusing the bytes of an x_rows send's source held while the executed wait named that source for writing, and raced when the wait named no buffer.

Read before the verdict: src/gemma/plan.py:1-80, src/gemma/oproj.py:1-80, src/gemma/stage_attention.py:1-80, src/gemma/qkv.py:1-80, src/gemma/attention.py:1-70, src/pythia/stage_out.py:1-80, src/schedule.py:1-75, src/gemma/layer.py:1-40, src/common/program.py:20-85, src/common/arena.py:18-97, src/common/exchange.py:20-99.
